# Will this change to a Trainium2 kernel pass its check?

The kernel runs 3 model parts in a row (pe, gru, lumina) on the 8 cores of one Trainium2 chip. It is written with Tile and Bass and kept as a source tree under src/, which a build step joins into one file. The check builds it, runs it in the instruction-level simulator with the race detector on, and compares the outputs with a reference. The source before the change passes.

## The change

~~~diff
--- a/src/lumina/mod.py
+++ b/src/lumina/mod.py
@@ -7,7 +7,7 @@
 def product(nc, a, t, k, s, stream, tk):
     pe = nc.tensor
     stream.need(pe, tk["cond"])
-    s.ct.up(pe.transpose(a.bank_bf(3, 12), t["lvrow"][:, :], k.ident[0:12, 0:12]))
+    s.ct.up(pe.transpose(a.bank_bf(2, 12), t["lvrow"][:, :], k.ident[0:12, 0:12]))
     s.cs.wait(pe, 1)
     for ch in range(c.K):
         stream.need(pe, tk["w_mod"][ch // 4])
@@ -16,7 +16,7 @@
     s.md.up(last)
 def silu(nc, a, t, s):
     s.ct.wait(nc.scalar, 1)
-    s.cs.up(nc.scalar.activation(t["condb"][:, :], a.bank_bf(3, 12), AF.Silu))
+    s.cs.up(nc.scalar.activation(t["condb"][:, :], a.bank_bf(2, 12), AF.Silu))
 def add_bias(nc, a, t, s, stream, tk):
     s.md.wait(nc.vector, 1)
     for n in range(3):
--- a/src/pe/back.py
+++ b/src/pe/back.py
@@ -3,10 +3,11 @@
 from src.pe import ln_m, load, mlp, proj
 def section(tc, a, t, k, ins, stream, tk):
     nc = tc.nc
-    s = sems(tc, "pb", "bb pp px ct cs md mv pj xa st ag fi fm fo ve rs hr tr h2 xm up ge dn fy y fin")
+    s = sems(tc, "pb", "vt vec bb pp px ct cs md mv pj xa st ag fi fm fo ve rs hr tr h2 xm up ge dn fy y fin")
     done = {}
     a.used.clear()
     with tc.tile_critical(name="pe_back", done=done):
+        ln_m.vectors(nc, a, t, k, s, stream, tk)
         mod.product(nc, a, t, k, s, stream, tk)
         proj.project(nc, a, t, s, "g")
         proj.project(nc, a, t, s, "e")
@@ -22,6 +23,7 @@
         for i in range(mlp.M):
             last = mlp.down_e(nc, a, t, i)
         s.dn.up(last)
+        ln_m.store_vectors(nc, a, t, s)
         mod.silu(nc, a, t, s)
         for own in "ge":
             ln_m.store(nc, a, t, s, nc.scalar, own)
--- a/src/pe/front.py
+++ b/src/pe/front.py
@@ -3,9 +3,9 @@
 from src.lumina import load as l_load
 from src.pe import attention, ln_a, load, proj, qkv
 from src.pe import config as c
-PE = "H12 T0 H2 T1 H2 X T2 H1 B T3 H1 C K0 T4 Q0 T5 k0 V0 T6 q0 V1 T7 K1 T8 Q1 T9 k1 V2 q1 V3 K2 Q2 k2 V4 q2"
-ACT = "T0 W T1 D T2 T3 C K0 T4 Q0 T5 V0 T6 V1 T7 K1 T8 Q1 T9 V2 V3 K2 Q2 V4"
-DVE = "A S0 G0 S1 N0 G1 S2 N1 W G2 X S3 N2 B G3 S4 N3 G4 S5 N4 G5 S6 N5 G6 k0 S7 N6 G7 q0 S8 N7 G8 S9 N8 G9 N9 k1 q1 k2 q2"
+PE = "H12 T0 H3 T1 H2 C T2 T3 B K0 T4 Q0 T5 k0 V0 T6 q0 V1 T7 K1 T8 Q1 T9 k1 V2 q1 V3 K2 Q2 k2 V4 q2"
+ACT = "T0 D T1 W T2 C T3 B K0 T4 Q0 T5 V0 T6 V1 T7 K1 T8 Q1 T9 V2 V3 K2 Q2 V4"
+DVE = "S0 G0 S1 N0 G1 S2 N1 G2 A S3 N2 G3 W S4 N3 G4 S5 N4 G5 S6 N5 G6 S7 N6 G7 S8 N7 G8 k0 S9 N8 G9 q0 N9 k1 q1 k2 q2"
 UNIT = {"K": lambda g: 2 * g, "Q": lambda g: 2 * g + 1}
 def steps(order):
     for step in order.split():
@@ -26,8 +26,6 @@
                 ln_a.transpose(nc, a, t, k, s, i)
             elif op == "H":
                 warm(nc, a, t, i)
-            elif op == "X":
-                ln_a.vectors(nc, a, t, k, s, stream, tk)
             elif op == "B":
                 ln_a.biases(nc, a, t, s, stream, tk)
             elif op == "C":
@@ -45,6 +43,8 @@
                 ln_a.scale_weights(nc, t, s, stream, tk, nc.scalar, range(4))
             elif op == "T":
                 ln_a.evacuate(nc, a, t, s, i)
+            elif op == "B":
+                ln_a.store_biases(nc, a, t, s, stream, tk)
             elif op == "C":
                 qkv.table_copies(nc, a, t, s)
             elif op == "V":
@@ -62,10 +62,6 @@
                 ln_a.scale_weights(nc, t, s, stream, tk, nc.vector, range(4, 8))
             elif op == "A":
                 ln_a.gain(nc, t, s, stream, tk)
-            elif op == "X":
-                ln_a.store_vectors(nc, a, t, s)
-            elif op == "B":
-                ln_a.store_biases(nc, a, t, s)
             else:
                 qkv.combine(nc, a, t, s, UNIT[op.upper()](i))
         attention.programs(nc, a, t, k, s)
--- a/src/pe/ln_a.py
+++ b/src/pe/ln_a.py
@@ -4,39 +4,34 @@
 AF = mybir.ActivationFunctionType
 ALU = mybir.AluOpType
 def gain(nc, t, s, stream, tk):
-    for ticket in tk["gb"]:
-        stream.need(nc.vector, ticket)
-    s.vec.up(nc.vector.tensor_copy(t["vec"][:, 50:58], t["gb_a"][:, 0, :]))
-def vectors(nc, a, t, k, s, stream, tk):
-    for ticket in tk["vec"]:
-        stream.need(nc.tensor, ticket)
-    s.vt.up(nc.tensor.transpose(a.bank_bf(7, 64)[:, 0:50], t["vrow"][:, :], k.ident[0:50, 0:50]))
-def store_vectors(nc, a, t, s):
-    s.vt.wait(nc.vector, 1)
-    s.vec.up(nc.vector.tensor_copy(t["vec"][:, 0:50], a.bank_bf(7, 64)[:, 0:50]))
+    stream.need(nc.vector, tk["gb"][0])
+    s.vec.up(nc.vector.tensor_copy(t["gain"][:, :], t["gb_a"][:, 0, :]))
 def biases(nc, a, t, s, stream, tk):
     pe = nc.tensor
-    for ticket in tk["gb"] + tk["w"] + [tk["bv"]]:
+    for ticket in [tk["gb"][1]] + tk["w"] + [tk["bv"]]:
         stream.need(pe, ticket)
+    s.cs.wait(pe, 2)
     b_a = t["gb_a"][:, 1, :]
     for m in range(2):
         for ch in range(c.K):
-            pe.matmul(a.bank(6, 1, at=m), lhsT=t["wraw"][:, m, ch, :], rhs=b_a[:, ch : ch + 1], start=ch == 0, stop=ch == c.K - 1)
-    row = a.bank(6, 128, rows=slice(0, 1), at=64)
+            pe.matmul(a.bank(7, 1, at=m), lhsT=t["wraw"][:, m, ch, :], rhs=b_a[:, ch : ch + 1], start=ch == 0, stop=ch == c.K - 1)
+    row = a.bank(7, 128, rows=slice(0, 1), at=64)
     for ch in range(c.K):
         pe.matmul(row, lhsT=b_a[:, ch : ch + 1], rhs=t["wraw"][:, 2, ch, :], start=ch == 0, stop=False)
     s.bm.up(pe.matmul(row, lhsT=t["ones"][0:1, 0:1], rhs=t["bvraw"][:, :], start=False, stop=True))
-def store_biases(nc, a, t, s):
-    s.bm.wait(nc.vector, 1)
-    s.vec.wait(nc.vector, 2)
-    s.be.up(nc.vector.tensor_tensor(out=t["beff"][:, 0:2], in0=a.bank(6, 2), in1=t["vec"][:, 0:2], op=ALU.add))
-    s.be.up(nc.vector.tensor_copy(t["bvrow"][:, :], a.bank(6, 128, rows=slice(0, 1), at=64)))
+def store_biases(nc, a, t, s, stream, tk):
+    for ticket in tk["bqk"]:
+        stream.need(nc.scalar, ticket)
+    s.bm.wait(nc.scalar, 1)
+    for m in range(2):
+        s.be.up(nc.scalar.activation(t["beff"][:, m : m + 1], a.bank(7, 1, at=m), AF.Identity, bias=t["bqk"][:, m : m + 1]))
+    s.be.up(nc.scalar.copy(t["bvrow"][:, :], a.bank(7, 128, rows=slice(0, 1), at=64)))
 def scale_weights(nc, t, s, stream, tk, eng, chunks):
     s.vec.wait(eng, 1)
     for ticket in tk["w"]:
         stream.need(eng, ticket)
     for ch in chunks:
-        out, w, g = t["wqkv"][:, :, ch, :], t["wraw"][:, :, ch, :], t["vec"][:, 50 + ch : 51 + ch]
+        out, w, g = t["wqkv"][:, :, ch, :], t["wraw"][:, :, ch, :], t["gain"][:, ch : ch + 1]
         if eng is nc.scalar:
             s.ws.up(eng.activation(out, w, AF.Copy, scale=g))
         else:
@@ -54,12 +49,12 @@
     s.rs.up(norm.rstd(nc, t["mv"][:, i, 1:2], t["rs"][:, i : i + 1], k.mhalf[:, 0:1], c.EPS, s.ve))
 def normalize(nc, t, s, i):
     s.rs.wait(nc.vector, i + 1)
-    s.tr.wait(nc.vector, i - 1)
-    s.hr.up(norm.normalize(nc, t["hrow"][:, i % 2, :], t["x"][:, i, :], t["mv"][:, i, 0:1], t["rs"][:, i : i + 1]))
+    s.tr.wait(nc.vector, i - 2)
+    s.hr.up(norm.normalize(nc, t[f"hrow{i % 3}"][:, :], t["x"][:, i, :], t["mv"][:, i, 0:1], t["rs"][:, i : i + 1]))
 def transpose(nc, a, t, k, s, i):
     s.hr.wait(nc.tensor, i + 1)
     s.ht.wait(nc.tensor, i - 1)
-    ps, h = a.bank_bf(i % 2), t["hrow"][:, i % 2, :]
+    ps, h = a.bank_bf(i % 2), t[f"hrow{i % 3}"]
     for ch in range(c.K):
         last = nc.tensor.transpose(ps[:, 128 * ch : 128 * ch + 128], h[:, ch :: c.K], k.ident)
     s.tr.up(last)
--- a/src/pe/ln_m.py
+++ b/src/pe/ln_m.py
@@ -5,6 +5,13 @@
 AF = mybir.ActivationFunctionType
 ALU = mybir.AluOpType
 SLOT = {"g": 10, "e": 11}
+def vectors(nc, a, t, k, s, stream, tk):
+    for ticket in tk["vec"]:
+        stream.need(nc.tensor, ticket)
+    s.vt.up(nc.tensor.transpose(a.bank_bf(3, 48, at=64), t["vrow"][:, :], k.ident[0:48, 0:48]))
+def store_vectors(nc, a, t, s):
+    s.vt.wait(nc.scalar, 1)
+    s.vec.up(nc.scalar.copy(t["vec"][:, :], a.bank_bf(3, 48, at=64)))
 def mv(t, own):
     return t["mv"][0 : OWN[own], SLOT[own], :]
 def rs(t, own):
@@ -54,13 +61,14 @@
             if j % 2:
                 s.tr.up(last)
 def scale(nc, t, s, eng, ch, out, ps):
-    g, b = t["vec"][:, 2 + ch : 3 + ch], t["vec"][:, 10 + ch : 11 + ch]
+    g, b = t["vec"][:, ch : ch + 1], t["vec"][:, 8 + ch : 9 + ch]
     if eng is nc.scalar:
         s.h2.up(eng.activation(out, ps, AF.Identity, bias=b, scale=g))
     else:
         s.h2.up(eng.tensor_scalar(out, ps, g, b, ALU.mult, ALU.add))
 def store(nc, a, t, s, eng, own):
     on_act = eng is nc.scalar
+    s.vec.wait(eng, 1)
     if own == "g":
         s.tr.wait(eng, 2 if on_act else 1)
         for ch in range(5, 8) if on_act else range(5):
--- a/src/pe/load.py
+++ b/src/pe/load.py
@@ -1,7 +1,7 @@
 from concourse import bass
 from src.common import rope
 from src.pe import config as c
-VECS = (("pe_b_q", 0, 1), ("pe_b_k", 1, 1), ("pe_g_m", 2, 8), ("pe_b_m", 10, 8), ("pe_b_up", 18, 32))
+VECS = (("pe_g_m", 0, 8), ("pe_b_m", 8, 8), ("pe_b_up", 16, 32))
 BC = ("pe_ls_a", "pe_b_o", "pe_ls_m", "pe_b_down")
 def first(nc, t, ins, stream):
     k = {}
@@ -9,12 +9,12 @@
     x = ins["pe_x"].rearrange("(n p) d -> p n d", p=128)
     for i in range(c.TILES):
         k["x", i] = stream.load(sp, t["x"][:, i, :], x[:, i, :])
-        if i == 1:
+        if i == 3:
             k["w"] = [stream.load(sp, t["wraw"][:, m, :, :], ins[name].rearrange("(p j) n -> p j n", j=8)) for m, name in enumerate(("pe_w_q", "pe_w_k", "pe_w_v"))]
+    k["cs"] = [x for j, name in enumerate(("pe_cos", "pe_sin")) for x in rope.load(stream, act, ins[name], t["csrow"], j, ((0, 4), (512, 4), (1024, 2)))]
     k["gb"] = [stream.load(act, t["gb_a"][:, j, :], ins[name].rearrange("(p j) -> p j", j=8)) for j, name in enumerate(("pe_g_a", "pe_b_a"))]
-    k["cs"] = [x for j, name in enumerate(("pe_cos", "pe_sin")) for x in rope.load(stream, act, ins[name], t["csrow"], j, ((0, 4), (512, 4), (1024, 2)))]
+    k["bqk"] = [stream.load(act, t["bqk"][:, j : j + 1], ins[name].rearrange("(p o) -> p o", o=1)) for j, name in enumerate(("pe_b_q", "pe_b_k"))]
     k["bv"] = stream.load(act, t["bvraw"][:, :], ins["pe_b_v"][:].partition_broadcast(1))
-    k["vec"] = [stream.load(act, t["vrow"][row : row + n, :], ins[name].rearrange("(c p) -> c p", p=128)) for name, row, n in VECS]
     return k
 def own_rows(nc, t, ins, pid):
     g = ins["pe_x"][c.FIRST :, :].rearrange("(t s) d -> t s d", t=c.STEPS)
@@ -24,8 +24,9 @@
         nc.sync.dma_start(out=t["xo_e"][64 * n : 64 * n + 64, :], in_=ins["pe_x"][bass.ds(pid * 64, 64), 512 * n : 512 * n + 512])
 def second(nc, t, ins, stream, tk):
     k = {}
-    for ticket in tk["w"] + tk["cs"] + tk["vec"]:
+    for ticket in tk["w"] + tk["cs"] + tk["gb"] + tk["bqk"] + [tk["bv"]]:
         stream.need(nc.sync, ticket)
+    k["vec"] = [stream.load(nc.sync, t["vrow"][row : row + n, :], ins[name].rearrange("(c p) -> c p", p=128)) for name, row, n in VECS]
     k["bc"] = [stream.load(nc.sync, t["bc_g"][:, j, :], ins[name][:].partition_broadcast(128)) for j, name in enumerate(BC)]
     k["bc_e"] = []
     for n in range(2):
--- a/src/pe/mlp.py
+++ b/src/pe/mlp.py
@@ -22,7 +22,7 @@
     s.up.up(last)
 def gelu(nc, a, t, s, m):
     s.up.wait(nc.scalar, m + 1)
-    s.ge.up(nc.scalar.activation(t["hid"][:, m, :], a.bank(UP_BANKS[m % 4], 160), AF.Gelu_apprx_tanh, bias=t["vec"][:, 18 + m : 19 + m]))
+    s.ge.up(nc.scalar.activation(t["hid"][:, m, :], a.bank(UP_BANKS[m % 4], 160), AF.Gelu_apprx_tanh, bias=t["vec"][:, 16 + m : 17 + m]))
 def down_g(nc, a, t, s, stream, tk, n):
     for i, m in enumerate(ORDER):
         s.ge.wait(nc.tensor, m + 1)
--- a/src/pe/plan.py
+++ b/src/pe/plan.py
@@ -4,14 +4,18 @@
     "hT": ("A", 20480, (128, 8, 1280), BF),
     "wraw": ("A", 40960, (128, 3, 8, 128), BF),
     "wqkv": ("A", 47104, (128, 3, 8, 128), BF),
-    "hrow": ("A", 53248, (128, 2, 1024), BF),
+    "hrow0": ("A", 53248, (128, 1024), BF),
+    "hrow1": ("A", 55296, (128, 1024), BF),
+    "hrow2": ("D", 30720, (128, 1024), BF),
     "qk0": ("A", 57344, (128, 2, 1280), BF),
     "csrow": ("A", 62464, (128, 2, 10, 32), BF),
     "w_down": ("A", 0, (128, 32, 1024), BF),
     "w_up": ("B", 0, (128, 8, 4096), BF),
     "w_o": ("C", 0, (128, 8, 1024), BF),
     "csdup": ("D", 19456, (128, 2, 10, 128), BF),
-    "vec": ("D", 3136, (128, 66), F32),
+    "vec": ("D", 3136, (128, 48), F32),
+    "gain": ("D", 3328, (128, 8), F32),
+    "bqk": ("D", 3872, (128, 2), BF),
     "gb_a": ("D", 3424, (128, 2, 8), BF),
     "mv": ("D", 3456, (128, 16, 2), F32),
     "rs": ("D", 3584, (128, 16), F32),
@@ -43,7 +47,7 @@
     "xb_e": ("D", 59392, (128, 512), F32),
     "h2T": ("D", 61440, (128, 8, 160), BF),
     "ones": ("D", 64000, (128, 128), BF),
-    "vrow": ("D", 64256, (50, 128), BF),
+    "vrow": ("D", 64256, (48, 128), BF),
     "hid": ("D", 4096, (128, 32, 160), BF),
     "bb_g": ("D", 19456, (96, 1024), F32),
     "bb_e": ("D", 23552, (128, 512), F32),
--- a/src/pe/qkv.py
+++ b/src/pe/qkv.py
@@ -14,7 +14,6 @@
 BLOCKS = ((0, 4, 2, 6, 0), (512, 4, 3, 7, 0), (1024, 2, 4, 5, 0))
 def table_transposes(nc, a, t, k, s):
     s.cd.wait(nc.tensor, 4)
-    s.be.wait(nc.tensor, 2)
     for j in range(2):
         tile = 0
         for at, w, *banks in BLOCKS:
@@ -62,7 +61,7 @@
 def values(nc, a, t, s, v):
     s.ws.wait(nc.tensor, 8)
     s.ht.wait(nc.tensor, 2 * v + 2)
-    s.cs.wait(nc.tensor, 2)
+    s.be.wait(nc.tensor, 3)
     s.vv.wait(nc.tensor, v - 1)
     for i in range(2):
         ps = a.bank(6 + v % 2, 128, at=128 * i)
~~~

## Review

Nothing has been printed yet beyond the change itself, which moves vectors into the back section, splits hrow into three tiles and moves the bias banks. What bytes does each tile in src/pe/plan.py occupy, and which ones lie at D 30720, D 3328 and D 3872?

~~~text
$ cat -n src/pe/plan.py | sed -n '1,80p'
1	from src.common.arena import BF, F32
2	PLAN = {
3	    "x": ("A", 0, (128, 10, 1024), BF),
4	    "hT": ("A", 20480, (128, 8, 1280), BF),
5	    "wraw": ("A", 40960, (128, 3, 8, 128), BF),
6	    "wqkv": ("A", 47104, (128, 3, 8, 128), BF),
7	    "hrow": ("A", 53248, (128, 2, 1024), BF),
8	    "qk0": ("A", 57344, (128, 2, 1280), BF),
9	    "csrow": ("A", 62464, (128, 2, 10, 32), BF),
10	    "w_down": ("A", 0, (128, 32, 1024), BF),
11	    "w_up": ("B", 0, (128, 8, 4096), BF),
12	    "w_o": ("C", 0, (128, 8, 1024), BF),
13	    "csdup": ("D", 19456, (128, 2, 10, 128), BF),
14	    "vec": ("D", 3136, (128, 66), F32),
15	    "gb_a": ("D", 3424, (128, 2, 8), BF),
16	    "mv": ("D", 3456, (128, 16, 2), F32),
17	    "rs": ("D", 3584, (128, 16), F32),
18	    "beff": ("D", 3648, (128, 4), F32),
19	    "raw": ("D", 3680, (128, 2, 12), F32),
20	    "mx": ("D", 3776, (128, 2, 2, 3), F32),
21	    "tiny": ("D", 3840, (128, 4), F32),
22	    "cosT": ("D", 4096, (128, 1280), BF),
23	    "sinT": ("D", 6656, (128, 1280), BF),
24	    "QT": ("D", 9216, (128, 1280), BF),
25	    "KT": ("D", 11776, (128, 1280), BF),
26	    "V": ("D", 14336, (128, 10, 192), BF),
27	    "bvrow": ("D", 18176, (1, 128), BF),
28	    "bvraw": ("D", 18432, (1, 128), BF),
29	    "rope_tmp": ("D", 32768, (128, 2, 512), BF),
30	    "PT": ("D", 19456, (128, 3, 1024), BF),
31	    "nmx": ("D", 25600, (128, 10, 128), BF),
32	    "nmT": ("D", 28160, (128, 1280), BF),
33	    "rc": ("D", 30720, (128, 2, 256), F32),
34	    "send_g": ("D", 34816, (128, 8, 96), BF),
35	    "send_e": ("D", 36352, (128, 8, 64), BF),
36	    "recv_g": ("D", 37376, (128, 8, 96), BF),
37	    "recv_e": ("D", 38912, (128, 8, 64), BF),
38	    "xo_g": ("D", 39936, (96, 1024), BF),
39	    "xo_e": ("D", 41984, (128, 512), BF),
40	    "bc_g": ("D", 43008, (128, 4, 1024), BF),
41	    "bc_e": ("D", 51200, (128, 4, 512), BF),
42	    "xb_g": ("D", 55296, (96, 1024), F32),
43	    "xb_e": ("D", 59392, (128, 512), F32),
44	    "h2T": ("D", 61440, (128, 8, 160), BF),
45	    "ones": ("D", 64000, (128, 128), BF),
46	    "vrow": ("D", 64256, (50, 128), BF),
47	    "hid": ("D", 4096, (128, 32, 160), BF),
48	    "bb_g": ("D", 19456, (96, 1024), F32),
49	    "bb_e": ("D", 23552, (128, 512), F32),
50	    "h2_g": ("D", 25600, (96, 1024), BF),
51	    "h2_e": ("D", 27648, (128, 512), BF),
52	    "y_g": ("D", 28672, (96, 1024), BF),
53	    "y_e": ("D", 30720, (128, 512), BF),
54	}
~~~

The plan places vec at D 3136, gb_a at D 3424, tiny at D 3840, cosT at D 4096, and rc and y_e both at D 30720, the start proposed for hrow2. Which files make up src, so that the front section can be opened?

~~~text
$ wc -l src/*
    1 src/NAME
  206 src/build.py
   49 src/common/arena.py
   15 src/common/attend.py
   51 src/common/consts.py
   10 src/common/exchange.py
   17 src/common/norm.py
   18 src/common/rope.py
   19 src/common/sems.py
   23 src/common/stream.py
    5 src/common/warm.py
    4 src/gru/config.py
   20 src/gru/drive.py
   16 src/gru/load.py
   32 src/gru/out.py
   22 src/gru/plan.py
   41 src/gru/recur.py
   46 src/lumina/attention.py
    7 src/lumina/config.py
   33 src/lumina/fold.py
   29 src/lumina/ln.py
   22 src/lumina/load.py
   28 src/lumina/mlp.py
   41 src/lumina/mod.py
   12 src/lumina/out.py
   62 src/lumina/plan.py
   13 src/lumina/proj.py
   43 src/lumina/qkv.py
    8 src/main.py
  133 src/pe/attention.py
   55 src/pe/back.py
    9 src/pe/config.py
   80 src/pe/front.py
   69 src/pe/ln_a.py
   81 src/pe/ln_m.py
   41 src/pe/load.py
   47 src/pe/mlp.py
   15 src/pe/out.py
   54 src/pe/plan.py
   38 src/pe/proj.py
   76 src/pe/qkv.py
   83 src/schedule.py
 1674 total
~~~

In src/pe/front.py, what stands in the three engine programs and which step letters are handled by each engine before the change?

~~~text
$ cat -n src/pe/front.py | sed -n '1,80p'
1	from src.common.sems import sems
2	from src.common.warm import warm
3	from src.lumina import load as l_load
4	from src.pe import attention, ln_a, load, proj, qkv
5	from src.pe import config as c
6	PE = "H12 T0 H2 T1 H2 X T2 H1 B T3 H1 C K0 T4 Q0 T5 k0 V0 T6 q0 V1 T7 K1 T8 Q1 T9 k1 V2 q1 V3 K2 Q2 k2 V4 q2"
7	ACT = "T0 W T1 D T2 T3 C K0 T4 Q0 T5 V0 T6 V1 T7 K1 T8 Q1 T9 V2 V3 K2 Q2 V4"
8	DVE = "A S0 G0 S1 N0 G1 S2 N1 W G2 X S3 N2 B G3 S4 N3 G4 S5 N4 G5 S6 N5 G6 k0 S7 N6 G7 q0 S8 N7 G8 S9 N8 G9 N9 k1 q1 k2 q2"
9	UNIT = {"K": lambda g: 2 * g, "Q": lambda g: 2 * g + 1}
10	def steps(order):
11	    for step in order.split():
12	        yield step[0], int(step[1:] or 0)
13	def section(tc, a, t, k, ins, stream):
14	    nc = tc.nc
15	    s = sems(tc, "pf", "vt vec bm be ws st ag ve rs hr tr ht cd ct cs pj qb rt t1 ro pv vv s mx nm nt st2 ex po ln rc nd pp wo fin")
16	    done = {}
17	    a.used.clear()
18	    with tc.tile_critical(name="pe_front", done=done):
19	        tk = load.first(nc, t, ins, stream)
20	        nc.scalar.preload_act_table_set("natural_log_exp_and_others")
21	        tk |= load.second(nc, t, ins, stream, tk)
22	        for i in range(c.TILES):
23	            ln_a.rstd(nc, t, k, s, i)
24	        for op, i in steps(PE):
25	            if op == "T":
26	                ln_a.transpose(nc, a, t, k, s, i)
27	            elif op == "H":
28	                warm(nc, a, t, i)
29	            elif op == "X":
30	                ln_a.vectors(nc, a, t, k, s, stream, tk)
31	            elif op == "B":
32	                ln_a.biases(nc, a, t, s, stream, tk)
33	            elif op == "C":
34	                qkv.table_transposes(nc, a, t, k, s)
35	            elif op == "V":
36	                qkv.values(nc, a, t, s, i)
37	            elif op in "KQ":
38	                qkv.project(nc, a, t, s, UNIT[op](i))
39	            else:
40	                qkv.rotate(nc, a, t, k, s, UNIT[op.upper()](i))
41	        for op, i in steps(ACT):
42	            if op == "D":
43	                qkv.duplicate(nc, t, s, stream, tk)
44	            elif op == "W":
45	                ln_a.scale_weights(nc, t, s, stream, tk, nc.scalar, range(4))
46	            elif op == "T":
47	                ln_a.evacuate(nc, a, t, s, i)
48	            elif op == "C":
49	                qkv.table_copies(nc, a, t, s)
50	            elif op == "V":
51	                qkv.store_values(nc, a, t, s, i)
52	            else:
53	                qkv.add_bias(nc, a, t, s, UNIT[op](i))
54	        for op, i in steps(DVE):
55	            if op == "S":
56	                ln_a.stats(nc, t, s, stream, tk, i)
57	            elif op == "G":
58	                ln_a.aggregate(nc, t, s, i)
59	            elif op == "N":
60	                ln_a.normalize(nc, t, s, i)
61	            elif op == "W":
62	                ln_a.scale_weights(nc, t, s, stream, tk, nc.vector, range(4, 8))
63	            elif op == "A":
64	                ln_a.gain(nc, t, s, stream, tk)
65	            elif op == "X":
66	                ln_a.store_vectors(nc, a, t, s)
67	            elif op == "B":
68	                ln_a.store_biases(nc, a, t, s)
69	            else:
70	                qkv.combine(nc, a, t, s, UNIT[op.upper()](i))
71	        attention.programs(nc, a, t, k, s)
72	        s.vv.wait(nc.sync, 5)
73	        s.ro.wait(nc.sync, 6)
74	        tk["w_down"] = load.down(nc, t, ins, stream, 1)
75	        tk |= l_load.modulation(nc, t, ins, stream)
76	        proj.fold_scale(nc, t, s, stream, tk)
77	        for eng in (nc.vector, nc.scalar, nc.tensor, nc.gpsimd):
78	            s.fin.up(eng.drain(fusable=True))
79	        done[(s.fin.sem, 4)] = a.touched()
80	    return tk
~~~

The plan shows no waits. In src/pe/ln_a.py, which waits and increments guard hrow, the transposes, the weights scaling and the evacuations?

~~~text
$ cat -n src/pe/ln_a.py | sed -n '1,80p'
1	from concourse import mybir
2	from src.common import norm
3	from src.pe import config as c
4	AF = mybir.ActivationFunctionType
5	ALU = mybir.AluOpType
6	def gain(nc, t, s, stream, tk):
7	    for ticket in tk["gb"]:
8	        stream.need(nc.vector, ticket)
9	    s.vec.up(nc.vector.tensor_copy(t["vec"][:, 50:58], t["gb_a"][:, 0, :]))
10	def vectors(nc, a, t, k, s, stream, tk):
11	    for ticket in tk["vec"]:
12	        stream.need(nc.tensor, ticket)
13	    s.vt.up(nc.tensor.transpose(a.bank_bf(7, 64)[:, 0:50], t["vrow"][:, :], k.ident[0:50, 0:50]))
14	def store_vectors(nc, a, t, s):
15	    s.vt.wait(nc.vector, 1)
16	    s.vec.up(nc.vector.tensor_copy(t["vec"][:, 0:50], a.bank_bf(7, 64)[:, 0:50]))
17	def biases(nc, a, t, s, stream, tk):
18	    pe = nc.tensor
19	    for ticket in tk["gb"] + tk["w"] + [tk["bv"]]:
20	        stream.need(pe, ticket)
21	    b_a = t["gb_a"][:, 1, :]
22	    for m in range(2):
23	        for ch in range(c.K):
24	            pe.matmul(a.bank(6, 1, at=m), lhsT=t["wraw"][:, m, ch, :], rhs=b_a[:, ch : ch + 1], start=ch == 0, stop=ch == c.K - 1)
25	    row = a.bank(6, 128, rows=slice(0, 1), at=64)
26	    for ch in range(c.K):
27	        pe.matmul(row, lhsT=b_a[:, ch : ch + 1], rhs=t["wraw"][:, 2, ch, :], start=ch == 0, stop=False)
28	    s.bm.up(pe.matmul(row, lhsT=t["ones"][0:1, 0:1], rhs=t["bvraw"][:, :], start=False, stop=True))
29	def store_biases(nc, a, t, s):
30	    s.bm.wait(nc.vector, 1)
31	    s.vec.wait(nc.vector, 2)
32	    s.be.up(nc.vector.tensor_tensor(out=t["beff"][:, 0:2], in0=a.bank(6, 2), in1=t["vec"][:, 0:2], op=ALU.add))
33	    s.be.up(nc.vector.tensor_copy(t["bvrow"][:, :], a.bank(6, 128, rows=slice(0, 1), at=64)))
34	def scale_weights(nc, t, s, stream, tk, eng, chunks):
35	    s.vec.wait(eng, 1)
36	    for ticket in tk["w"]:
37	        stream.need(eng, ticket)
38	    for ch in chunks:
39	        out, w, g = t["wqkv"][:, :, ch, :], t["wraw"][:, :, ch, :], t["vec"][:, 50 + ch : 51 + ch]
40	        if eng is nc.scalar:
41	            s.ws.up(eng.activation(out, w, AF.Copy, scale=g))
42	        else:
43	            s.ws.up(eng.tensor_scalar(out, w, g, None, ALU.mult))
44	def stats(nc, t, s, stream, tk, i):
45	    stream.need(nc.vector, tk["x", i])
46	    raw = t["raw"][:, i % 2, :]
47	    for j in range(2):
48	        s.st.up(nc.vector.bn_stats(out=raw[:, 6 * j : 6 * j + 6], in_=t["x"][:, i, 512 * j : 512 * j + 512]))
49	def aggregate(nc, t, s, i):
50	    s.st.wait(nc.vector, 2 * i + 2)
51	    s.ag.up(nc.vector.bn_aggr(out=t["mv"][:, i, :], in_=t["raw"][:, i % 2, :]))
52	def rstd(nc, t, k, s, i):
53	    s.ag.wait(nc.gpsimd, i + 1)
54	    s.rs.up(norm.rstd(nc, t["mv"][:, i, 1:2], t["rs"][:, i : i + 1], k.mhalf[:, 0:1], c.EPS, s.ve))
55	def normalize(nc, t, s, i):
56	    s.rs.wait(nc.vector, i + 1)
57	    s.tr.wait(nc.vector, i - 1)
58	    s.hr.up(norm.normalize(nc, t["hrow"][:, i % 2, :], t["x"][:, i, :], t["mv"][:, i, 0:1], t["rs"][:, i : i + 1]))
59	def transpose(nc, a, t, k, s, i):
60	    s.hr.wait(nc.tensor, i + 1)
61	    s.ht.wait(nc.tensor, i - 1)
62	    ps, h = a.bank_bf(i % 2), t["hrow"][:, i % 2, :]
63	    for ch in range(c.K):
64	        last = nc.tensor.transpose(ps[:, 128 * ch : 128 * ch + 128], h[:, ch :: c.K], k.ident)
65	    s.tr.up(last)
66	def evacuate(nc, a, t, s, i):
67	    s.tr.wait(nc.scalar, i + 1)
68	    ps = a.bank_bf(i % 2).rearrange("p (c r) -> p c r", c=c.K)
69	    s.ht.up(nc.scalar.copy(t["hT"][:, :, 128 * i : 128 * i + 128], ps))
~~~

In src/pe/qkv.py, which banks do the table transposes, units and values use, and which waits stand before each?

~~~text
$ cat -n src/pe/qkv.py | sed -n '1,80p'
1	from concourse import mybir
2	from src.common import rope
3	from src.pe import config as c
4	AF = mybir.ActivationFunctionType
5	ALU = mybir.AluOpType
6	def unit(m):
7	    at, n = c.GROUPS[m // 2]
8	    return (0 if m % 2 else 1), at, n, ("QT" if m % 2 else "KT")
9	def duplicate(nc, t, s, stream, tk):
10	    for ticket in tk["cs"]:
11	        stream.need(nc.scalar, ticket)
12	    for made in rope.duplicate(nc, t["csrow"], t["csdup"], c.TILES):
13	        s.cd.up(made)
14	BLOCKS = ((0, 4, 2, 6, 0), (512, 4, 3, 7, 0), (1024, 2, 4, 5, 0))
15	def table_transposes(nc, a, t, k, s):
16	    s.cd.wait(nc.tensor, 4)
17	    s.be.wait(nc.tensor, 2)
18	    for j in range(2):
19	        tile = 0
20	        for at, w, *banks in BLOCKS:
21	            for n in range(w):
22	                last = rope.transpose(nc, t["csdup"], j, tile, w, n, k.ident, a.bank(banks[j], 128 * w))
23	                tile += 1
24	        s.ct.up(last)
25	def table_copies(nc, a, t, s):
26	    for j, out in enumerate(("cosT", "sinT")):
27	        s.ct.wait(nc.scalar, j + 1)
28	        nc.scalar.copy(t[out][:, 0:1024], a.bank(BLOCKS[0][2 + j], 1024))
29	        s.cs.up(nc.scalar.copy(t[out][:, 1024:1280], a.bank(BLOCKS[2][2 + j], 256)))
30	def project(nc, a, t, s, m):
31	    col, at, n, _ = unit(m)
32	    s.ws.wait(nc.tensor, 8)
33	    s.ht.wait(nc.tensor, (at + n) // 128)
34	    s.cs.wait(nc.tensor, 2)
35	    s.qb.wait(nc.tensor, m - 1)
36	    ps = a.bank(2 + m % 2, n)
37	    for ch in range(c.K):
38	        last = nc.tensor.matmul(ps, lhsT=t["wqkv"][:, col, ch, :], rhs=t["hT"][:, ch, at : at + n], start=ch == 0, stop=ch == c.K - 1)
39	    s.pj.up(last)
40	def add_bias(nc, a, t, s, m):
41	    col, at, n, _ = unit(m)
42	    s.be.wait(nc.scalar, 2)
43	    s.pj.wait(nc.scalar, m + 1)
44	    s.qb.up(nc.scalar.activation(t["qk0"][:, col, at : at + n], a.bank(2 + m % 2, n), AF.Identity, bias=t["beff"][:, col : col + 1]))
45	def rotate(nc, a, t, k, s, m):
46	    col, at, n, _ = unit(m)
47	    s.qb.wait(nc.tensor, m + 1)
48	    s.cs.wait(nc.tensor, 2)
49	    s.t1.wait(nc.tensor, m - 1)
50	    s.rt.up(nc.tensor.matmul(a.bank(4 + m % 2, n), lhsT=k.rot, rhs=t["qk0"][:, col, at : at + n], start=True, stop=True))
51	def combine(nc, a, t, s, m):
52	    col, at, n, out = unit(m)
53	    cols = slice(at, at + n)
54	    tmp, dst = t["rope_tmp"][:, m % 2, 0:n], t[out][:, cols]
55	    s.cs.wait(nc.vector, 2)
56	    s.qb.wait(nc.vector, m + 1)
57	    nc.vector.tensor_tensor(out=dst, in0=t["qk0"][:, col, cols], in1=t["cosT"][:, cols], op=ALU.mult)
58	    s.rt.wait(nc.vector, m + 1)
59	    s.t1.up(nc.vector.tensor_tensor(out=tmp, in0=a.bank(4 + m % 2, n), in1=t["sinT"][:, cols], op=ALU.mult))
60	    s.t1.wait(nc.vector, m + 1)
61	    s.ro.up(nc.vector.tensor_tensor(out=dst, in0=dst, in1=tmp, op=ALU.add))
62	def values(nc, a, t, s, v):
63	    s.ws.wait(nc.tensor, 8)
64	    s.ht.wait(nc.tensor, 2 * v + 2)
65	    s.cs.wait(nc.tensor, 2)
66	    s.vv.wait(nc.tensor, v - 1)
67	    for i in range(2):
68	        ps = a.bank(6 + v % 2, 128, at=128 * i)
69	        for ch in range(c.K):
70	            nc.tensor.matmul(ps, lhsT=t["hT"][:, ch, 128 * (2 * v + i) : 128 * (2 * v + i) + 128], rhs=t["wqkv"][:, 2, ch, :], start=ch == 0, stop=False)
71	        last = nc.tensor.matmul(ps, lhsT=t["ones"][0:1, :], rhs=t["bvrow"][:, :], start=False, stop=True)
72	    s.pv.up(last)
73	def store_values(nc, a, t, s, v):
74	    s.pv.wait(nc.scalar, v + 1)
75	    out = t["V"][:, 2 * v : 2 * v + 2, :].rearrange("p n (x d) -> p n x d", x=3)[:, :, 0::2, :]
76	    s.vv.up(nc.scalar.copy(out, a.bank(6 + v % 2, 256).rearrange("p (n x d) -> p n x d", n=2, x=2)))
~~~

Table transposes use banks 2 to 7, biases move from bank 6 to bank 7, and normalize gets a third hrow slot. Among the hazards are the vrow lifetime, bank 3 in the back section and the hrow2 bytes. The front section returns tk. In src/pe/back.py, in what order do the engines run there, and which steps stand before the new store_vectors on the scalar engine?

~~~text
$ cat -n src/pe/back.py | sed -n '1,55p'
1	from src.common.sems import sems
2	from src.lumina import mod
3	from src.pe import ln_m, load, mlp, proj
4	def section(tc, a, t, k, ins, stream, tk):
5	    nc = tc.nc
6	    s = sems(tc, "pb", "bb pp px ct cs md mv pj xa st ag fi fm fo ve rs hr tr h2 xm up ge dn fy y fin")
7	    done = {}
8	    a.used.clear()
9	    with tc.tile_critical(name="pe_back", done=done):
10	        mod.product(nc, a, t, k, s, stream, tk)
11	        proj.project(nc, a, t, s, "g")
12	        proj.project(nc, a, t, s, "e")
13	        ln_m.transpose(nc, a, t, k, s, "g")
14	        ln_m.fold_mix(nc, a, t, k, s)
15	        ln_m.transpose(nc, a, t, k, s, "e")
16	        for m in range(mlp.M):
17	            mlp.up(nc, a, t, s, stream, tk, m)
18	        s.md.wait(nc.sync, 1)
19	        tk["w_down"] = load.down(nc, t, ins, stream, 0) + tk["w_down"]
20	        for n in range(2):
21	            mlp.down_g(nc, a, t, s, stream, tk, n)
22	        for i in range(mlp.M):
23	            last = mlp.down_e(nc, a, t, i)
24	        s.dn.up(last)
25	        mod.silu(nc, a, t, s)
26	        for own in "ge":
27	            ln_m.store(nc, a, t, s, nc.scalar, own)
28	        for m in range(mlp.M):
29	            mlp.gelu(nc, a, t, s, m)
30	        mod.add_bias(nc, a, t, s, stream, tk)
31	        for n in range(2):
32	            proj.add(nc, a, t, s, "g", n)
33	            ln_m.stats(nc, t, s, "g", n)
34	        ln_m.aggregate(nc, t, s, "g")
35	        proj.add(nc, a, t, s, "e")
36	        ln_m.stats(nc, t, s, "e")
37	        ln_m.aggregate(nc, t, s, "e")
38	        ln_m.normalize(nc, t, s, "g")
39	        ln_m.fold_out(nc, a, t, s)
40	        ln_m.store(nc, a, t, s, nc.vector, "g")
41	        ln_m.normalize(nc, t, s, "e")
42	        ln_m.store(nc, a, t, s, nc.vector, "e")
43	        for n in range(2):
44	            mlp.finish(nc, a, t, s, "g", n)
45	        s.dn.wait(nc.vector, 3)
46	        s.xm.wait(nc.vector, 2)
47	        mlp.finish(nc, a, t, s, "e")
48	        proj.prepare(nc, t, s, stream, tk)
49	        ln_m.prepare(nc, t, s)
50	        for own in "ge":
51	            ln_m.rstd(nc, t, k, s, own)
52	        ln_m.residual(nc, t, s)
53	        for eng in (nc.vector, nc.scalar, nc.tensor, nc.gpsimd):
54	            s.fin.up(eng.drain(fusable=True))
55	        done[(s.fin.sem, 4)] = a.touched()
~~~

The change shows only parts of src/pe/ln_m.py. In src/pe/ln_m.py, which banks do the transposes use, which engines read vec, and which waits stand before them?

~~~text
$ cat -n src/pe/ln_m.py | sed -n '1,80p'
1	from concourse import mybir
2	from src.common import norm
3	from src.pe import config as c
4	from src.pe.proj import OWN, bc
5	AF = mybir.ActivationFunctionType
6	ALU = mybir.AluOpType
7	SLOT = {"g": 10, "e": 11}
8	def mv(t, own):
9	    return t["mv"][0 : OWN[own], SLOT[own], :]
10	def rs(t, own):
11	    return t["rs"][0 : OWN[own], SLOT[own] : SLOT[own] + 1]
12	def stats(nc, t, s, own, n=0):
13	    s.xa.wait(nc.vector, n + 1 if own == "g" else 3)
14	    raw = t["raw"][0 : OWN[own], SLOT[own] - 10, 6 * n : 6 * n + 6]
15	    s.st.up(nc.vector.bn_stats(out=raw, in_=t["xb_" + own][:, 512 * n : 512 * n + 512]))
16	def aggregate(nc, t, s, own):
17	    parts = 2 if own == "g" else 1
18	    s.st.wait(nc.vector, 2 if own == "g" else 3)
19	    s.ag.up(nc.vector.bn_aggr(out=mv(t, own), in_=t["raw"][0 : OWN[own], SLOT[own] - 10, 0 : 6 * parts]))
20	    if own == "e":
21	        s.ag.wait(nc.vector, 2)
22	        s.fi.up(norm.fold_in(nc, mv(t, "e")))
23	def fold_mix(nc, a, t, k, s):
24	    s.fi.wait(nc.tensor, 1)
25	    s.fm.up(norm.fold_mix(nc, a.bank(3, 2), k.mix2, mv(t, "e")))
26	def fold_out(nc, a, t, s):
27	    s.fm.wait(nc.vector, 1)
28	    s.fo.up(nc.vector.tensor_copy(mv(t, "e"), a.bank(3, 2)))
29	    s.fo.wait(nc.vector, 1)
30	    s.fo.up(norm.fold_out(nc, mv(t, "e")))
31	def rstd(nc, t, k, s, own):
32	    if own == "g":
33	        s.ag.wait(nc.gpsimd, 1)
34	    else:
35	        s.fo.wait(nc.gpsimd, 2)
36	    s.rs.up(norm.rstd(nc, mv(t, own)[:, 1:2], rs(t, own), k.mhalf[0 : OWN[own], 0:1], c.EPS, s.ve, 1.0 if own == "g" else -1.0))
37	def normalize(nc, t, s, own):
38	    s.rs.wait(nc.vector, 1 if own == "g" else 2)
39	    s.hr.up(norm.normalize(nc, t["h2_" + own][:, :], t["xb_" + own][:, :], mv(t, own)[:, 0:1], rs(t, own)))
40	def transpose(nc, a, t, k, s, own):
41	    h = t["h2_" + own]
42	    if own == "g":
43	        s.hr.wait(nc.tensor, 1)
44	        for ch in range(c.K):
45	            ps = a.bank_bf(4 + ch // 5, 96, at=128 * (ch % 5))
46	            last = nc.tensor.transpose(ps, h[:, 128 * ch : 128 * ch + 128], k.ident[0:96, 0:96])
47	            if ch in (4, 7):
48	                s.tr.up(last)
49	    else:
50	        s.hr.wait(nc.tensor, 2)
51	        s.fo.wait(nc.tensor, 1)
52	        for j in range(4):
53	            last = nc.tensor.transpose(a.bank_bf(3 - j // 2, 128, at=128 * (j % 2)), h[:, 128 * j : 128 * j + 128], k.ident)
54	            if j % 2:
55	                s.tr.up(last)
56	def scale(nc, t, s, eng, ch, out, ps):
57	    g, b = t["vec"][:, 2 + ch : 3 + ch], t["vec"][:, 10 + ch : 11 + ch]
58	    if eng is nc.scalar:
59	        s.h2.up(eng.activation(out, ps, AF.Identity, bias=b, scale=g))
60	    else:
61	        s.h2.up(eng.tensor_scalar(out, ps, g, b, ALU.mult, ALU.add))
62	def store(nc, a, t, s, eng, own):
63	    on_act = eng is nc.scalar
64	    if own == "g":
65	        s.tr.wait(eng, 2 if on_act else 1)
66	        for ch in range(5, 8) if on_act else range(5):
67	            scale(nc, t, s, eng, ch, t["h2T"][:, ch, 0:96], a.bank_bf(4 + ch // 5, 96, at=128 * (ch % 5)))
68	    else:
69	        s.tr.wait(eng, 4 if on_act else 3)
70	        for j in range(2, 4) if on_act else range(2):
71	            for f in range(2):
72	                scale(nc, t, s, eng, 4 * f + j, t["h2T"][:, 4 * f + j, 96:160], a.bank_bf(3 - j // 2, 64, at=128 * (j % 2) + 64 * f))
73	def prepare(nc, t, s):
74	    s.px.wait(nc.gpsimd, 2)
75	    for own in "ge":
76	        s.bb.up(nc.gpsimd.tensor_tensor(out=t["bb_" + own][:, :], in0=bc(t, own, 2), in1=bc(t, own, 3), op=ALU.mult))
77	def residual(nc, t, s):
78	    for own in "ge":
79	        s.hr.wait(nc.gpsimd, 1 if own == "g" else 2)
80	        s.bb.wait(nc.gpsimd, 2)
~~~

The plan places rc at D 30720 and PT at D 19456, but their use was not shown. In src/pe/attention.py, what orders the first writes to PT and the PSUM banks after the front steps?

~~~text
$ cat -n src/pe/attention.py | sed -n '1,80p'
1	from concourse import mybir
2	from src.common import attend
3	from src.pe import config as c
4	AF = mybir.ActivationFunctionType
5	BLOCKS = (512, 768, 1024, 0, 256)
6	Q, PER = 256, 5
7	CHUNKS = ((0, 512), (512, 512), (1024, 256))
8	SPREAD = (1, 1, 1, 1, 2)
9	def head(h):
10	    return slice(64 * h, 64 * h + 64)
11	def tile(b, i):
12	    return BLOCKS[b] // 128 + i
13	def use(p):
14	    return 2 * p + p // 6
15	def score_pair(nc, a, t, s, p):
16	    b, i, (at, w) = p // 6, p % 6 // 3, CHUNKS[p % 3]
17	    u = use(p)
18	    s.mx.wait(nc.tensor, u - 1)
19	    if p == 0:
20	        s.ro.wait(nc.tensor, 6)
21	        s.ht.wait(nc.tensor, 10)
22	        s.qb.wait(nc.tensor, 6)
23	    q = slice(128 * tile(b, i), 128 * tile(b, i) + 128)
24	    for h in range(2):
25	        last = nc.tensor.matmul(a.bank((u + h) % 3, w), lhsT=t["QT"][head(h), q], rhs=t["KT"][head(h), at : at + w], start=True, stop=True)
26	    s.s.up(last)
27	def max_pair(nc, a, t, s, p):
28	    s.s.wait(nc.vector, p + 1)
29	    i = p // 3
30	    for h in range(2):
31	        s.mx.up(attend.maxima(nc, a.bank((use(p) + h) % 3, CHUNKS[p % 3][1]), t["mx"][:, i % 2, h, p % 3 : p % 3 + 1]))
32	def negate(nc, t, s, i):
33	    s.mx.wait(nc.vector, use(3 * i + 2) + 2)
34	    out = t["nmx"][:, tile(i // 2, i % 2), :].rearrange("p (x d) -> p x d", x=2)[:, :, 0]
35	    s.nm.up(attend.negate(nc, t["mx"][:, i % 2, :, :], out))
36	def turn_maxima(nc, a, t, k, s, b):
37	    u = use(6 * b + 5) + 2
38	    s.mx.wait(nc.tensor, u - 2)
39	    s.nm.wait(nc.tensor, 2 * b + 2)
40	    ps = a.bank_bf(u % 3, 256, rows=slice(0, 65))
41	    for i in range(2):
42	        last = nc.tensor.transpose(ps[:, 128 * i : 128 * i + 128], t["nmx"][:, tile(b, i), 0:65], k.ident)
43	    s.nt.up(last)
44	def store_maxima(nc, a, t, s, b):
45	    u = use(6 * b + 5) + 2
46	    s.nt.wait(nc.vector, b + 1)
47	    s.mx.up(nc.vector.tensor_copy(t["nmT"][0:65, BLOCKS[b] : BLOCKS[b] + Q], a.bank_bf(u % 3, 256, rows=slice(0, 65))))
48	def scores(nc, a, t, s, n):
49	    b, pair = n // PER, 4 + 2 * (n % 2)
50	    s.mx.wait(nc.tensor, use(6 * b + 5) + 3)
51	    s.ex.wait(nc.tensor, n - 1)
52	    if n == 0:
53	        s.t1.wait(nc.tensor, 6)
54	        s.vv.wait(nc.tensor, 5)
55	    q = slice(BLOCKS[b], BLOCKS[b] + Q)
56	    for kt in range(2):
57	        j = 2 * (n % PER) + kt
58	        keys = slice(128 * j, 128 * j + 128)
59	        for h in range(2):
60	            nc.tensor.matmul(a.bank(pair + h, Q, at=Q * kt), lhsT=t["KT"][head(h), keys], rhs=t["QT"][head(h), q], start=kt == 0, stop=False, skip_group_check=True)
61	    for h in range(2):
62	        r = slice(64 * h, 64 * h + 1)
63	        both = t["nmT"][r, q].unsqueeze(1).broadcast_to([1, 2, Q])
64	        last = nc.tensor.matmul(a.bank(pair + h).rearrange("p (n q) -> p n q", n=2), lhsT=t["ones"][r, :], rhs=both, start=False, stop=True, skip_group_check=True)
65	    s.st2.up(last)
66	def exponentials(nc, a, t, s, n):
67	    s.st2.wait(nc.scalar, n + 1)
68	    s.po.wait(nc.scalar, n - 2)
69	    s.ex.up(nc.scalar.activation(t["PT"][:, n % 3, :], a.bank(4 + 2 * (n % 2), 1024), AF.Exp, scale=c.SCALE))
70	def weigh(nc, a, t, s, n):
71	    b = n // PER
72	    s.ex.wait(nc.tensor, n + 1)
73	    if n % PER == 0:
74	        s.nd.wait(nc.tensor, 2 * b)
75	    for kt in range(2):
76	        j = 2 * (n % PER) + kt
77	        for h in range(2):
78	            last = nc.tensor.matmul(a.bank(3, Q, at=Q * h), lhsT=t["V"][:, j, 64 * h : 64 * h + 128], rhs=t["PT"][:, n % 3, 512 * h + Q * kt : 512 * h + Q * kt + Q],
79	                                    start=j == 0 and h == 0, stop=j == c.TILES - 1, skip_group_check=True)
80	    s.po.up(last)
~~~

fold_mix and the e transposes also use bank 3, behind fi, hr and fo waits. Still open is vrow at D 64256, now read only in the back section. Which offsets do the tiles of src/lumina/plan.py, among them lvrow, condb, w_mod and bmod, have?

~~~text
$ cat -n src/lumina/plan.py | sed -n '1,62p'
1	from src.common.arena import BF, F32
2	EARLY = {
3	    "w_mod": ("A", 0, (128, 12, 1152), BF),
4	    "modv": ("D", 14336, (65, 384), F32),
5	    "bmod": ("D", 64512, (65, 384), BF),
6	    "lvrow": ("D", 18688, (12, 128), BF),
7	    "condb": ("D", 18944, (128, 12), BF),
8	}
9	PLAN = {
10	    "lw_oa": ("A", 0, (128, 8, 1536), BF),
11	    "lw_ob": ("A", 24576, (128, 4, 1536), BF),
12	    "lw_gate": ("A", 36864, (128, 12, 512), BF),
13	    "lw_up": ("A", 49152, (128, 12, 512), BF),
14	    "lw_down": ("C", 0, (128, 4, 1536), BF),
15	    "lwraw": ("D", 32768, (128, 12, 576), BF),
16	    "lwqkv": ("D", 46592, (128, 6, 576), BF),
17	    "modT": ("D", 53504, (128, 72), F32),
18	    "scaleT": ("D", 53792, (128, 72), F32),
19	    "modb": ("D", 54080, (128, 72), BF),
20	    "lbias": ("D", 54240, (128, 16), F32),
21	    "lgv": ("D", 54304, (128, 4), F32),
22	    "mod2": ("D", 54400, (128, 384), F32),
23	    "mod5": ("D", 55936, (128, 384), F32),
24	    "cosL": ("D", 57472, (128, 256), BF),
25	    "sinL": ("D", 57984, (128, 256), BF),
26	    "lcsdup": ("B", 57344, (128, 2, 2, 128), BF),
27	    "hn_own": ("D", 59008, (128, 6, 32), BF),
28	    "hn_all": ("D", 59392, (128, 8, 6, 32), BF),
29	    "lcs": ("D", 62464, (128, 2, 2, 32), BF),
30	    "lraw": ("D", 62752, (128, 12), F32),
31	    "lmv": ("D", 62816, (128, 4), F32),
32	    "ltiny": ("D", 62848, (128, 4), F32),
33	    "lmx": ("D", 62880, (128, 8), F32),
34	    "lgrow": ("D", 63168, (3, 128), BF),
35	    "modrow": ("D", 27904, (72, 128), F32),
36	    "hn2": ("B", 0, (128, 6, 256), BF),
37	    "lqg": ("B", 3072, (128, 3, 256), BF),
38	    "lsq": ("B", 4608, (128, 3, 256), BF),
39	    "lrs": ("B", 6144, (128, 3, 256), F32),
40	    "ltmp": ("B", 9216, (128, 3, 256), BF),
41	    "lrope": ("B", 10752, (128, 3, 256), BF),
42	    "lk2": ("B", 12288, (64, 256), BF),
43	    "lV": ("B", 12800, (128, 2, 3, 128), BF),
44	    "lP": ("B", 14336, (128, 3, 2, 256), BF),
45	    "lnmx": ("B", 17408, (128, 2, 3, 64), BF),
46	    "lnmT": ("B", 18176, (128, 2, 256), BF),
47	    "lrc": ("B", 19200, (128, 2, 256), F32),
48	    "lmix": ("B", 21248, (128, 2, 256), BF),
49	    "lsend": ("B", 22272, (128, 2, 8, 32), BF),
50	    "lrecv": ("B", 23296, (128, 2, 8, 32), BF),
51	    "lrb": ("B", 24320, (128, 4, 32), BF),
52	    "lxm": ("B", 24576, (128, 384), F32),
53	    "lh2": ("B", 26112, (128, 384), BF),
54	    "lh2_own": ("B", 26880, (128, 12, 32), BF),
55	    "lh2_all": ("B", 27648, (128, 8, 12, 32), BF),
56	    "lsg": ("B", 33792, (128, 4, 256), F32),
57	    "lhid": ("B", 37888, (128, 4, 256), BF),
58	    "lps": ("B", 39936, (128, 2, 1536), BF),
59	    "lpr": ("B", 46080, (128, 2, 1536), BF),
60	    "ly": ("B", 52224, (128, 384), BF),
61	    "lt32": ("B", 53248, (128, 384), F32),
62	}
~~~

The layout question is answered: lvrow ends at D 18944 and bmod starts at D 64512, where vrow ends after 256 bytes. The new bqk tile is bfloat16 and serves as the bias operand of a scalar activation, which no printed line does so far. Where in lib/concourse/bass.py or its neighbours is activation defined, and where is bias checked?

~~~text
$ grep -rnE 'def activation\(|isinstance\(bias|bias\.dtype|bias=|\bbias\b.*assert|_check.*bias' lib/concourse
(library or docs, not printed)
~~~

rc shares D 30720 with the new hrow2. In the rest of src/pe/attention.py, which engine writes rc, behind which waits, and in what order do the programs begin?

~~~text
$ cat -n src/pe/attention.py | sed -n '80,133p'
80	    s.po.up(last)
81	def invert(nc, a, t, s, b):
82	    s.po.wait(nc.scalar, PER * b + PER)
83	    s.nd.wait(nc.scalar, 2 * b - 2)
84	    rc = t["rc"][:, b % 2, :]
85	    for h in range(2):
86	        s.ln.up(attend.log_sums(nc, a.bank(3, Q, rows=head(1 - h), at=Q * h), rc[head(h)]))
87	    s.ln.wait(nc.scalar, 2 * b + 2)
88	    s.rc.up(attend.inverse(nc, rc))
89	def divide(nc, a, t, s, b):
90	    s.rc.wait(nc.vector, b + 1)
91	    at = BLOCKS[b]
92	    for h in range(2):
93	        ps, rc = a.bank(3, Q, rows=head(h), at=Q * h), t["rc"][head(h), b % 2, :]
94	        if at < c.FIRST:
95	            out = t["send_e"][head(h), at // 64 : at // 64 + 4, :]
96	            cut = lambda x: x.rearrange("p (r i) -> p r i", r=4)
97	        else:
98	            step = (at - c.FIRST) // 128
99	            out = t["send_g"][head(h), :, :].rearrange("p r (t i) -> p t r i", t=6)[:, step : step + 2, :, :]
100	            cut = lambda x: x.rearrange("p (t r i) -> p t r i", t=2, r=8)
101	        s.nd.up(attend.weigh(nc, out, cut(ps), cut(rc)))
102	def programs(nc, a, t, k, s):
103	    n_blocks = len(BLOCKS)
104	    for p in range(6):
105	        score_pair(nc, a, t, s, p)
106	    turn_maxima(nc, a, t, k, s, 0)
107	    scores(nc, a, t, s, 0)
108	    for n in range(PER * n_blocks):
109	        b, p = n // PER, 6 * (n // PER + 1) + sum(SPREAD[: n % PER])
110	        if n + 1 < PER * n_blocks and (n + 1) % PER:
111	            scores(nc, a, t, s, n + 1)
112	        if b + 1 < n_blocks:
113	            for x in range(SPREAD[n % PER]):
114	                score_pair(nc, a, t, s, p + x)
115	        weigh(nc, a, t, s, n)
116	        if n % PER == PER - 1 and b + 1 < n_blocks:
117	            turn_maxima(nc, a, t, k, s, b + 1)
118	            scores(nc, a, t, s, n + 1)
119	    for n in range(PER * n_blocks):
120	        exponentials(nc, a, t, s, n)
121	        if n % PER == PER - 1:
122	            invert(nc, a, t, s, n // PER)
123	    for b in range(n_blocks):
124	        for p in range(6 * b, 6 * b + 6):
125	            max_pair(nc, a, t, s, p)
126	            if p % 6 == 3:
127	                negate(nc, t, s, 2 * b)
128	            if p % 6 == 0 and b > 1:
129	                divide(nc, a, t, s, b - 2)
130	        negate(nc, t, s, 2 * b + 1)
131	        store_maxima(nc, a, t, s, b)
132	    divide(nc, a, t, s, n_blocks - 2)
133	    divide(nc, a, t, s, n_blocks - 1)
~~~

Attention lines close rc: scalar writes it after po, behind tensor work later than the T steps. In lib/concourse/numerics/act.py, which types may scale and bias have?

~~~text
$ cat -n lib/concourse/numerics/act.py | sed -n '1,66p'
(library or docs, not printed)
~~~

The last result showed that scale and bias may be per-partition columns, without naming a type for such a column. Does the changed kernel pass the check?

## Verdict

1. Change: vrow's transpose moves to pe_back, hrow gains a third slot, and biases move to bank 7 with the scalar engine as reader.
2. Bytes: hrow2 fills D 30720 to 32768, between nmT and rope_tmp. It shares rc, which scalar writes only after po, behind the T steps on tensor. vec ends at 3328, where gain starts; bqk sits between tiny (3856) and cosT (4096). vrow ends at 64512, where bmod starts; lvrow lies at 18688, so vrow survives.
3. hrow: slot i%3 was last read by transpose i-3; tr at i-2 covers it.
4. Bank 7: before, tensor's cs 2 waits kept values behind the table copies there; biases now wait cs 2, values wait be 3, and add_bias needs be 2, the two beff writes.
5. Orders: tensor C needs D, which precedes W on scalar; T2 and T3 precede B on both engines; N3 to N9 wait for earlier T steps. No cycle results.
6. Bank 3 in pe_back: scalar copies vec before silu, so cs orders fold_mix; the e transposes wait hr 2, after vector's vec wait. Product's bank 2 is reused after cs.
7. Weightiest, still open: the bfloat16 bias column and the 2-byte bqk loads. No line read forbids them; acceptance is likely.

Forecast: passes.

## The check

~~~text
tile_stack_pe_gru_lumina.py: 40 modules, 1514 lines
Relative error of output 0 in the simulator: 3.135e-03
Relative error of output 1 in the simulator: 4.352e-03
Relative error of output 2 in the simulator: 4.836e-03
1 passed
~~~

## What the pass rests on

The check passed, with relative errors from 3.135e-03 to 4.836e-03, so the bfloat16 bias and the 2-byte loads are accepted. The new wait on cs in biases separates two users of bank 7. Which lines under src/pe now wait on or raise cs, and is that wait the first on tensor?

~~~text
$ grep -rnE 's\.cs\.|^PE = |^ACT = |a\.bank\(7|BLOCKS = ' src/pe
src/pe/front.py:6:PE = "H12 T0 H3 T1 H2 C T2 T3 B K0 T4 Q0 T5 k0 V0 T6 q0 V1 T7 K1 T8 Q1 T9 k1 V2 q1 V3 K2 Q2 k2 V4 q2"
src/pe/front.py:7:ACT = "T0 D T1 W T2 C T3 B K0 T4 Q0 T5 V0 T6 V1 T7 K1 T8 Q1 T9 V2 V3 K2 Q2 V4"
src/pe/ln_a.py:13:    s.cs.wait(pe, 2)
src/pe/ln_a.py:17:            pe.matmul(a.bank(7, 1, at=m), lhsT=t["wraw"][:, m, ch, :], rhs=b_a[:, ch : ch + 1], start=ch == 0, stop=ch == c.K - 1)
src/pe/ln_a.py:18:    row = a.bank(7, 128, rows=slice(0, 1), at=64)
src/pe/ln_a.py:27:        s.be.up(nc.scalar.activation(t["beff"][:, m : m + 1], a.bank(7, 1, at=m), AF.Identity, bias=t["bqk"][:, m : m + 1]))
src/pe/ln_a.py:28:    s.be.up(nc.scalar.copy(t["bvrow"][:, :], a.bank(7, 128, rows=slice(0, 1), at=64)))
src/pe/attention.py:5:BLOCKS = (512, 768, 1024, 0, 256)
src/pe/qkv.py:14:BLOCKS = ((0, 4, 2, 6, 0), (512, 4, 3, 7, 0), (1024, 2, 4, 5, 0))
src/pe/qkv.py:28:        s.cs.up(nc.scalar.copy(t[out][:, 1024:1280], a.bank(BLOCKS[2][2 + j], 256)))
src/pe/qkv.py:33:    s.cs.wait(nc.tensor, 2)
src/pe/qkv.py:47:    s.cs.wait(nc.tensor, 2)
src/pe/qkv.py:54:    s.cs.wait(nc.vector, 2)
~~~

The grep showed that under src/pe the wait at src/pe/ln_a.py line 13 stands first on tensor, since B precedes K0, and that the cs increments come from the scalar table copies at src/pe/qkv.py line 28. Does the check report a race on bank 7 once this wait alone is gone?

The wait of tensor for cs 2 in biases holds the bias products out of bank 7 until scalar has copied the sine table from banks 6 and 7. Step T3, just ahead on tensor, waits for ht 2, which T1 raises before C on scalar, and for hr 4, which N3 raises on vector; neither orders the copies. Without the wait the bias products may overwrite sine columns that scalar still reads, and the race detector should report a write by tensor against a read by scalar in PSUM.

~~~diff
--- a/src/pe/ln_a.py
+++ b/src/pe/ln_a.py
@@ -10,7 +10,6 @@
     pe = nc.tensor
     for ticket in [tk["gb"][1]] + tk["w"] + [tk["bv"]]:
         stream.need(pe, ticket)
-    s.cs.wait(pe, 2)
     b_a = t["gb_a"][:, 1, :]
     for m in range(2):
         for ch in range(c.K):
~~~

~~~text
tile_stack_pe_gru_lumina.py: 40 modules, 1513 lines
E   concourse.bass_interp.WorkerRaceCondition: Worker process crashed during simulation: 1 (exit code 1), 2 (exit code 1), 3 (exit code 1), 4 (exit code 1), 5 (exit code 1), 6 (exit code 1), 7 (exit code 1), 8 (exit code 1)
E   Worker 1 raised bass_rust.PsumBankConflict: PSUM bank conflict (core 0): Activation READ(banks67) and the earlier PE WRITE(banks67) both use PSUM bank 7, partitions 0-31, and nothing orders them: the earlier instruction is PE instruction #85 and engine Activation is only synchronized with PE instructions through #61. Two engines may not access one 2048-byte PSUM bank within the same 32-partition quadrant at the same time, reads included and whether or not their bytes overlap (here partitions 0-127 on PE and 0-127 on Activation): the bank is one single-ported RAM per partition and the hardware does not arbitrate. On trn2 the NEFF runs to completion and NRT reports TRAINIUM_NC_ERROR_TYPE_PSUM_COLLISION (NRT_EXEC_COMPLETED_WITH_ERR, code 1004), a colliding read can return corrupted data and a colliding Activation or DVE write is mostly dropped; measured for every pairing of a PE write, an Activation read or write and a DVE read or write in one block, clean across quadrants and across banks. Order the two with a semaphore wait, or put them on different banks. (neuron-cc's scheduler f
E   Prior Instruction I-393 :  PE Matmult out=[dt.float32@banks67_set+513:[[1024, 128], [1, 1]]] in=[dt.bfloat16@timed_kernel/gb_a_124_set+15:[[16, 128], [1, 1]], dt.bfloat16@timed_kernel/wraw_110_set+1920:[[3072, 128], [1, 128]]] start_tensor_calc=False stop_tensor_calc=True tile_size=(128, 128) tile_position=(0, 0)  layer=timed_kernel
E   Current Instruction I-650 : ACT TensorCopy wait:S[pf_ct]>=2 out=[dt.bfloat16@timed_kernel/sinT_132_set:[[1280, 128], [1, 1024]]] in=[dt.float32@banks67_set:[[1024, 128], [1, 1024]]]  layer=timed_kernel
E   Prior WRITE AP: PhysicalAccessPattern(ap=[[1024, 128], [1, 1]], offset=513, dtype=dt.float32, dynamic_ap_info=None, memref='banks67', memsetref='banks67_set', shape_register=None, bass_ap=None)
E   Current READ AP: PhysicalAccessPattern(ap=[[1024, 128], [1, 1024]], offset=0, dtype=dt.float32, dynamic_ap_info=None, memref='banks67', memsetref='banks67_set', shape_register=None, bass_ap=None)
E   Prior Instruction Traceback:
E     File "test_sim_stack_pe_gru_lumina.py", line 1161, in test_tile_stack_pe_gru_lumina
E       _rtest()
E     File "test_sim_stack_pe_gru_lumina.py", line 867, in test_tile_stack_pe_gru_lumina
E       _ret = tile_stack_pe_gru_lumina_kernel(tc, ins, outs)
E     File "src/main.py:8, in tile_stack_pe_gru_lumina_kernel
E       schedule__run(tc, ins, outs)
E     File "src/schedule.py:32, in schedule__run
E       tk = pe_front__section(tc, a, t, k, ins, stream)
E     File "src/pe/front.py:30, in pe_front__section
E       pe_ln_a__biases(nc, a, t, s, stream, tk)
E     File "src/pe/ln_a.py:16, in pe_ln_a__biases
E       pe.matmul(a.bank(7, 1, at=m), lhsT=t["wraw"][:, m, ch, :], rhs=b_a[:, ch : ch + 1], start=ch == 0, stop=ch == pe_config__K - 1)
E   Current Instruction Traceback:
E     File "test_sim_stack_pe_gru_lumina.py", line 1161, in test_tile_stack_pe_gru_lumina
E       _rtest()
E     File "test_sim_stack_pe_gru_lumina.py", line 867, in test_tile_stack_pe_gru_lumina
E       _ret = tile_stack_pe_gru_lumina_kernel(tc, ins, outs)
E     File "src/main.py:8, in tile_stack_pe_gru_lumina_kernel
E       schedule__run(tc, ins, outs)
E     File "src/schedule.py:32, in schedule__run
E       tk = pe_front__section(tc, a, t, k, ins, stream)
E     File "src/pe/front.py:49, in pe_front__section
E       pe_qkv__table_copies(nc, a, t, s)
E     File "src/pe/qkv.py:27, in pe_qkv__table_copies
E       nc.scalar.copy(t[out][:, 0:1024], a.bank(pe_qkv__BLOCKS[0][2 + j], 1024))
E   (The other workers' errors are in this exception's `raised`, and on stderr.)
1 failed
~~~

## Why

In src/pe/ln_a.py the changed biases puts its products in bank 7, from which table_copies in src/pe/qkv.py reads sine columns. The tensor engine's wait for cs 2 holds the products back until scalar has made those copies. The changed kernel passed; with that wait alone removed, the check failed: worker 1 raised PsumBankConflict on bank 7, with the matmul of biases as the earlier instruction and the scalar copy as the later, and nothing ordering them. The runs do not isolate the other edits, such as hrow2 or the later vec loads.

In both passing versions a tensor wait stood between the bias products and the table work in their shared bank, be 2 before the change and cs 2 after it, and the run without the latter failed.

Read before the verdict: src/pe/plan.py:1-80, src/pe/front.py:1-80, src/pe/ln_a.py:1-80, src/pe/qkv.py:1-80, src/pe/back.py:1-55, src/pe/ln_m.py:1-80, src/pe/attention.py:1-80, src/lumina/plan.py:1-62, src/pe/attention.py:80-133, lib/concourse/numerics/act.py:1-66.
